# Will this change to a Trainium2 kernel pass its check?

The kernel runs 3 model parts in a row (fastc, vitl, phimoe) on the 8 cores of one Trainium2 chip. It is written with Tile and Bass and kept as a source tree under src/, which a build step joins into one file. The check builds it, runs it in the instruction-level simulator with the race detector on, and compares the outputs with a reference. The source before the change passes.

## The change

~~~diff
--- a/src/fastc/conv.py
+++ b/src/fastc/conv.py
@@ -1,10 +1,9 @@
 from src.common.consts import add_row
-from src.common.engines import section
+from src.common.engines import Banks, section
 from src.common.names import ACT, ALU
 from src.common.norms import Turner, in_turn
 from src.common.warm import keep_warm, stay_warm
 from src.fastc.config import EPS, GROUPS, HALO, ROWS, TAPS, WINDOW
-from src.fastc.ffn import add_bias
 def project(m, f, done, key, w, hT, order):
     nc, pe, dve, made = m.nc, m.pe, m.dve, []
     for g in range(GROUPS):
@@ -25,28 +24,30 @@
     for g in range(GROUPS if key == "b_pw2" else 0):
         done.at(out[g], f.norm.xn[g])
     return out
-def gated(m, f, g, hT):
+def gated(m, f, hT):
     nc, pe, act, dve = m.nc, m.pe, m.act, m.dve
-    (rows, at), first = f.row("b_pw1"), f.late.at["b_pw1"]
-    for bank, half in ((g, 1), (2 + g, 0)):
-        for t in range(4):
-            ps, c = m.arena.bank(bank)[:, t * ROWS : (t + 1) * ROWS], 512 * half + 128 * t
-            for n, k in enumerate(in_turn(4, g == 0)):
-                pe.wait(hT[k])
-                nc.tensor.matmul(ps, lhsT=f.pw1[:, k, c : c + 128], rhs=f.hT[:, g, k, :], start=n == 0, stop=False)
-            last = add_bias(m, ps, f.late.rows, first + 4 * half + t, ROWS)
-        ready = pe.did(last)
-        src = m.arena.bank(bank)[:, 0 : 4 * ROWS].rearrange("p (k t) -> p k t", t=ROWS)
-        if half:
-            act.wait(ready)
-            gate = act.did(nc.scalar.activation(out=f.gate[:, g, :, :], in_=src, func=ACT.Tanh, scale=0.5))
-        else:
-            dve.wait(ready, gate)
-            c = HALO + g * ROWS
-            made = dve.did(nc.vector.scalar_tensor_tensor(f.u[:, :, c : c + ROWS], f.gate[:, g, :, :], 1.0, src, ALU.add, ALU.mult))
+    gates, values, (rows, at) = Banks(m, (0, 1)), Banks(m, (2, 3)), f.row("b_pw1")
+    for t in range(4):
+        b = [gates.take(), values.take()]
+        ps = [m.arena.bank(i)[:, 0:WINDOW] for i in b]
+        nc.tensor.matmul(ps[1], lhsT=rows[:, t * 128 : t * 128 + 128], rhs=m.const.pick[:, at, 0:WINDOW], start=True, stop=False)
+        for j, c in ((0, 512 + t * 128), (1, t * 128)):
+            out = ps[j].rearrange("p (g t) -> p g t", g=GROUPS)
+            for n, k in enumerate(in_turn(4)):
+                pe.wait(hT[0][k], hT[1][k])
+                last = nc.tensor.matmul(out, lhsT=f.pw1[:, k, c : c + 128], rhs=f.hT[:, :, k, :], start=j == 0 and n == 0, stop=n == 3)
+            ready = pe.did(last)
+            if j == 0:
+                act.wait(ready)
+                gate = act.did(nc.scalar.activation(out=f.gate[:, t, :], in_=ps[0], func=ACT.Tanh, scale=0.5, bias=f.gate_bias(t)))
+                gates.give(b[0], gate)
+        dve.wait(ready, gate)
+        made = dve.did(nc.vector.scalar_tensor_tensor(f.u[:, t, HALO : HALO + WINDOW], f.gate[:, t, :], 1.0, ps[1], ALU.add, ALU.mult))
+        values.give(b[1], made)
     dve.wait(made)
-    c = WINDOW if g else HALO
-    return dve.did(nc.vector.tensor_scalar(f.u[:, :, c : c + HALO], f.u[:, :, c : c + HALO], f.mask[:, g : g + 1], None, ALU.mult))
+    for side, c in ((0, HALO), (1, WINDOW)):
+        made = dve.did(nc.vector.tensor_scalar(f.u[:, :, c : c + HALO], f.u[:, :, c : c + HALO], f.mask[:, side : side + 1], None, ALU.mult))
+    return made
 def conv(m, f):
     nc, pe, act, dve, pool, s = m.nc, m.pe, m.act, m.dve, m.pool, f.norm
     xn_block = lambda g: lambda k: s.xn[g][0:ROWS, 128 * k : 128 * k + 128]
@@ -60,12 +61,13 @@
         xn = project(m, f, done, "b_o", f.wo, turned_mix, in_turn(4))
         done.at(pe.now(), f.wo)
         keep_warm(m, 7)
+        hT = []
         for g in range(GROUPS):
             turner.flip(xn_block(g), 4, xn[g])
-            hT = turner.scaled(f.hT[:, g, :, :], 4, lambda k: f.cols("g_c", k), lambda k: f.cols("b_c", k), alone=g == 0)
-            made = gates = gated(m, f, g, hT)
-        tanh = act.now()
-        done.at(tanh, f.gate)
+            keep_warm(m, 3 if g else 6)
+            hT.append(turner.scaled(f.hT[:, g, :, :], 4, lambda k: f.cols("g_c", k), lambda k: f.cols("b_c", k), alone=g == 0))
+        made = gates = gated(m, f, hT)
+        done.at(act.now(), f.gate, m.arena.pairs[0])
         keep_warm(m, 2)
         pe.wait(made, zero)
         conved = []
@@ -80,15 +82,16 @@
         keep_warm(m, 4)
         def turned_dw(g):
             turner.flip(xn_block(g), 4, xn[g])
+            keep_warm(m, 2, 3)
             return turner.scaled(f.hT[:, g, :, :], 4, lambda k: f.cols("g_dw", k), lambda k: f.cols("b_dw", k), ACT.Silu)
         done.at(pe.now(), f.u)
-        done.at(gates, f.gate, f.u)
+        done.at(gates, f.gate, f.u, m.arena.pairs[1])
         pe.wait(xn[1])
         project(m, f, done, "b_pw2", f.pw2, turned_dw, range(4))
         done.at(pe.now(), f.hT)
         stay_warm(m, 7)
-        done.pe = [f.mix_got, m.const.ident, m.const.pick, f.rows, f.late.rows, f.pw1, f.diag, f.pw2, *m.arena.pairs[0:3]]
-        done.act = [f.late.cols, m.arena.pairs[0]]
-        done.dve = [f.x, *s.own(), *s.xn, f.late.cols, f.mask, m.arena.pairs[1]]
+        done.pe = [f.mix_got, m.const.ident, m.const.pick, f.rows, f.pw1, f.diag, f.pw2, *m.arena.pairs[0:3]]
+        done.act = [f.late.cols]
+        done.dve = [f.x, *s.own(), *s.xn, f.late.cols, f.mask]
         done.pool = [s.rstd, s.mv, m.const.half, f.u]
 
--- a/src/fastc/ffn.py
+++ b/src/fastc/ffn.py
@@ -2,55 +2,50 @@
 from src.common.engines import Banks, section
 from src.common.names import ACT, ALU
 from src.common.norms import Turner, in_turn
-from src.common.warm import stay_warm
+from src.common.warm import keep_warm
 from src.fastc.config import GROUPS, HIDDEN, ROWS
-TILES = 6
 def add_bias(m, out, rows, r, n):
     return m.nc.tensor.matmul(out, lhsT=rows[:, :], rhs=m.const.ident[:, r : r + 1].to_broadcast([128, n]), start=False, stop=True)
-def up_group(m, f, g, up, columns, key, hT, banks):
+def up_tiles(m, f, up, tag, hT, banks):
     nc, pe, act, ticks = m.nc, m.pe, m.act, []
-    for first in range(0, 16, TILES):
-        b, n = banks.take(), min(TILES, 16 - first)
-        for t in range(first, first + n):
-            ps = m.arena.bank(b)[:, (t - first) * ROWS : (t - first + 1) * ROWS]
-            for i, k in enumerate(in_turn(4, g == 0)):
-                pe.wait(hT[k])
-                nc.tensor.matmul(ps, lhsT=up[:, k, t * 128 : (t + 1) * 128], rhs=f.hT[:, g, k, :], start=i == 0, stop=False)
-            last = add_bias(m, ps, columns.rows, columns.at[key] + t, ROWS)
+    for t in range(16):
+        b = banks.take()
+        ps = m.arena.bank(b)[:, 0 : GROUPS * ROWS].rearrange("p (g t) -> p g t", g=GROUPS)
+        for i, k in enumerate(in_turn(4)):
+            pe.wait(hT[0][k], hT[1][k])
+            last = nc.tensor.matmul(ps, lhsT=up[:, k, t * 128 : (t + 1) * 128], rhs=f.hT[:, :, k, :], start=i == 0, stop=i == 3)
         act.wait(pe.did(last))
-        src, out = m.arena.bank(b)[:, 0 : n * ROWS], f.hid[:, g, first : first + n, :].rearrange("p k t -> p (k t)")
-        t = act.did(nc.scalar.activation(out=out, in_=src, func=ACT.Silu))
-        banks.give(b, t)
-        ticks += [t] * n
+        ticks.append(act.did(nc.scalar.activation(out=f.hid[:, :, t, :], in_=ps, func=ACT.Silu, bias=f.cols(f"b_{tag}up", t))))
+        banks.give(b, ticks[t])
     return ticks
-def ffn(m, f, x, tag, up, down, meanwhile, tail, now=(0, 1)):
+def ffn(m, f, x, tag, up, down, meanwhile, tail, warm, now=(0, 1)):
     nc, pe, act, s = m.nc, m.pe, m.act, f.norm
     rows, columns = 16 // len(down), f.early if tag == "f1" else f.late
     row, at = f.row("b_" + tag + "down")
     with section(m, "ffn_" + tag) as done:
         meanwhile.before()
-        turner, banks, hid = Turner(m, done, f.hT, ROWS), Banks(m, (0, 1, 2, 3)), []
+        turner, hT = Turner(m, done, f.hT, ROWS), []
         for g in range(GROUPS):
             turner.flip(lambda k: s.xn[g][0:ROWS, 128 * k : 128 * k + 128], 4)
             done.at(pe.now(), s.xn[g])
-            hT = turner.scaled(f.hT[:, g, :, :], 4, lambda k: f.cols("g_" + tag, k), lambda k: f.cols("b_" + tag, k), alone=g == 0)
-            if g == 0:
-                meanwhile.emit()
-            hid.append(up_group(m, f, g, up, columns, f"b_{tag}up", hT, banks))
-        meanwhile.later(hid[1][0])
+            keep_warm(m, 3 if g else warm, 3)
+            hT.append(turner.scaled(f.hT[:, g, :, :], 4, lambda k: f.cols("g_" + tag, k), lambda k: f.cols("b_" + tag, k), alone=g == 0))
+        meanwhile.emit()
+        hid = up_tiles(m, f, up, tag, hT, Banks(m, (0, 1, 2, 3)))
+        meanwhile.later(hid[1])
         done.at(pe.now(), f.hT, m.arena.pairs[0], m.arena.pairs[1])
         done.at(act.now(), m.arena.pairs[0], m.arena.pairs[1])
         for g in range(GROUPS):
             ps = m.arena.bank(4 + g)[0:ROWS, :]
             add_row(m, ps, row, at, ROWS)
             for k in range(16):
-                pe.wait(hid[g][k])
+                pe.wait(hid[k])
                 last = nc.tensor.matmul(ps, lhsT=f.hid[:, g, k, :], rhs=down[k // rows][:, k % rows, :], start=False, stop=k == 15)
             made = pe.did(last)
             if g in now:
                 join(m, f, done, x, g, made, tail)
         meanwhile.end()
-        done.pe += [up, *down, f.rows, columns.rows, m.const.ident, m.const.pick, f.hid, m.arena.pairs[2]]
+        done.pe += [up, *down, f.rows, m.const.ident, m.const.pick, f.hid, m.arena.pairs[2]]
         done.act += [columns.cols, f.hid]
         done.dve += [f.x, *s.own(), columns.cols]
         done.pool += [s.rstd, s.mv, m.const.half]
--- a/src/fastc/qkv.py
+++ b/src/fastc/qkv.py
@@ -3,6 +3,7 @@
 from src.common.exchange import swap
 from src.common.names import ACT, ALU
 from src.common.norms import Turner, in_turn
+from src.common.warm import keep_warm
 from src.fastc.config import GROUPS, HALO, OWN, OWN_ROWS, ROWS
 from src.fastc.ffn import add_bias
 HALF = OWN // 2
@@ -36,12 +37,13 @@
             sent[g, i] = dve.did(nc.vector.tensor_tensor(out, by_head(f.straight[:, i, :]), by_head(f.turned[:, i, :]), ALU.add))
         for g in range(GROUPS):
             turner.flip(lambda k: s.xn[g][0:ROWS, 128 * k : 128 * k + 128], 4)
+            keep_warm(m, 2 if g else 5, 4)
             hT = turner.scaled(f.hT[:, g, :, :], 4, lambda k: f.cols("g_a", k), lambda k: f.cols("b_a", k), alone=g == 0)
             project(g, 0, hT)
             project(g, 1, hT)
             rotate(g, 0)
             rotate(g, 1)
-        done.pe = [*s.xn, f.late.rows, m.const.ident, f.hT, f.wqk, f.rot, f.raw, *m.arena.pairs[0:2]]
+        done.pe = [*s.xn, f.late.rows, m.const.ident, m.const.pick, f.hT, f.wqk, f.rot, f.raw, *m.arena.pairs[0:3]]
         done.act = [f.raw, f.late.cols, m.arena.pairs[0]]
         done.dve = [f.late.cols, f.trigT, f.raw, f.straight, f.turned, f.qk, m.arena.pairs[1]]
 def values(m, f):
--- a/src/fastc/start.py
+++ b/src/fastc/start.py
@@ -90,7 +90,9 @@
             act.did(nc.scalar.copy(out=f.wqk[:, :, :, c, :], in_=w[:, :, :].rearrange("p k (h c) -> p k h c", c=64)))
     def end(self):
         m, f, nc, pe, act = self.m, self.f, self.m.nc, self.m.pe, self.m.act
-        f.late.turn(m, 0, line=act)
+        act.wait(f.late.turn(m, 0, line=act))
+        c = f.late.at["b_pw1"] + 4
+        act.did(nc.scalar.mul(f.late.cols[:, c : c + 4], f.late.cols[:, c : c + 4], 0.5))
         pe.wait(self.trig)
         for j in range(2):
             ps = m.arena.bank16(1)[:, j * OWN : (j + 1) * OWN]
--- a/src/fastc/state.py
+++ b/src/fastc/state.py
@@ -42,7 +42,7 @@
         self.rinv = at("fc_rinv", [ROWS, 4], F32, S + 28128)
         self.mix_send = at("fc_mix_send", [ROWS, 8, GROUPS, 64], BF16, MIX)
         self.mix_got = at("fc_mix_got", [ROWS, GROUPS, 512], BF16, MIX + 2048)
-        self.gate = at("fc_gate", [128, GROUPS, 4, ROWS], F32, S)
+        self.gate = at("fc_gate", [128, 4, WINDOW], F32, S)
         self.u = at("fc_u", [128, 4, 224], BF16, S + 2688)
         self.y0 = [at(f"fc_y0{j}", [ROWS, 512], BF16, S + 8192 + 1024 * j) for j in range(2)]
         self.cT = [at(f"fc_cT{j}", [128, 4, 80], BF16, MIX + 2112 + 640 * j) for j in range(2)]
@@ -58,6 +58,8 @@
     def qk_bias(self, h):
         c = self.late.n - 8 + h
         return self.late.cols[:, c : c + 1]
+    def gate_bias(self, t):
+        return self.cols("b_pw1", 4 + t)
     def row_in(self, key):
         p, c = self.row_at[key]
         return self.rows[p : p + 1, c, :]
--- a/src/schedule.py
+++ b/src/schedule.py
@@ -22,7 +22,7 @@
 from src.vitl.state import Vitl
 def fastc(m, f, v, h, stream):
     start(m, f, stream)
-    ffn(m, f, f.xin, "f1", f.f1up, f.f1down, Meanwhile(m, f), then_norm(m, f, EPS))
+    ffn(m, f, f.xin, "f1", f.f1up, f.f1down, Meanwhile(m, f), then_norm(m, f, EPS), 3)
     with opened(m, [f.qT[0:64, :], f.kT[0:64, :]], 2) as cc:
         queries_keys(m, f)
         cc.send(*to_heads(f))
@@ -38,7 +38,7 @@
     with opened(m, [c[:, :, :, :] for c in v.c_all], 2) as cc:
         conv(m, f)
         stream.start(10, 11)
-        ffn(m, f, f.x, "f2", f.f2up, f.f2down, Fold(m, v), then_out(m, f), now=(0,))
+        ffn(m, f, f.x, "f2", f.f2up, f.f2down, Fold(m, v), then_out(m, f), 9, now=(0,))
         turn_out(m, f, 0)
         cc.send(to_next(f, v, 0))
         second_group(m, f)
~~~

## Review

The change rewrites gated in conv.py, the FFN up projection, and the gate layout in state.py, and adds warm-up matmuls. This look asks how src/fastc/conv.py stands before the change, from its first line on.

~~~text
$ cat -n src/fastc/conv.py | sed -n '1,80p'
1	from src.common.consts import add_row
2	from src.common.engines import section
3	from src.common.names import ACT, ALU
4	from src.common.norms import Turner, in_turn
5	from src.common.warm import keep_warm, stay_warm
6	from src.fastc.config import EPS, GROUPS, HALO, ROWS, TAPS, WINDOW
7	from src.fastc.ffn import add_bias
8	def project(m, f, done, key, w, hT, order):
9	    nc, pe, dve, made = m.nc, m.pe, m.dve, []
10	    for g in range(GROUPS):
11	        add_row(m, m.arena.bank(4 + g)[0:ROWS, :], *f.row(key), ROWS)
12	    for g in range(GROUPS):
13	        ps, ticks = m.arena.bank(4 + g)[0:ROWS, :], hT(g)
14	        for n, k in enumerate(order):
15	            pe.wait(ticks[k])
16	            last = nc.tensor.matmul(ps, lhsT=f.hT[:, g, k, :], rhs=w[:, k, :], start=False, stop=n == 3)
17	        made.append(pe.did(last))
18	    def add(g):
19	        dve.wait(made[g])
20	        t = dve.did(nc.vector.tensor_tensor(f.x[:, g, :], m.arena.bank(4 + g)[0:ROWS, :], f.x[:, g, :], ALU.add))
21	        if key == "b_pw2":
22	            done.at(t, m.arena.pairs[2])
23	        return f.x[:, g, :], t
24	    out = f.norm.norm_both(m, [lambda: add(0), lambda: add(1)], EPS)
25	    for g in range(GROUPS if key == "b_pw2" else 0):
26	        done.at(out[g], f.norm.xn[g])
27	    return out
28	def gated(m, f, g, hT):
29	    nc, pe, act, dve = m.nc, m.pe, m.act, m.dve
30	    (rows, at), first = f.row("b_pw1"), f.late.at["b_pw1"]
31	    for bank, half in ((g, 1), (2 + g, 0)):
32	        for t in range(4):
33	            ps, c = m.arena.bank(bank)[:, t * ROWS : (t + 1) * ROWS], 512 * half + 128 * t
34	            for n, k in enumerate(in_turn(4, g == 0)):
35	                pe.wait(hT[k])
36	                nc.tensor.matmul(ps, lhsT=f.pw1[:, k, c : c + 128], rhs=f.hT[:, g, k, :], start=n == 0, stop=False)
37	            last = add_bias(m, ps, f.late.rows, first + 4 * half + t, ROWS)
38	        ready = pe.did(last)
39	        src = m.arena.bank(bank)[:, 0 : 4 * ROWS].rearrange("p (k t) -> p k t", t=ROWS)
40	        if half:
41	            act.wait(ready)
42	            gate = act.did(nc.scalar.activation(out=f.gate[:, g, :, :], in_=src, func=ACT.Tanh, scale=0.5))
43	        else:
44	            dve.wait(ready, gate)
45	            c = HALO + g * ROWS
46	            made = dve.did(nc.vector.scalar_tensor_tensor(f.u[:, :, c : c + ROWS], f.gate[:, g, :, :], 1.0, src, ALU.add, ALU.mult))
47	    dve.wait(made)
48	    c = WINDOW if g else HALO
49	    return dve.did(nc.vector.tensor_scalar(f.u[:, :, c : c + HALO], f.u[:, :, c : c + HALO], f.mask[:, g : g + 1], None, ALU.mult))
50	def conv(m, f):
51	    nc, pe, act, dve, pool, s = m.nc, m.pe, m.act, m.dve, m.pool, f.norm
52	    xn_block = lambda g: lambda k: s.xn[g][0:ROWS, 128 * k : 128 * k + 128]
53	    with section(m, "conv") as done:
54	        turner = Turner(m, done, f.hT, ROWS)
55	        for c in (slice(0, HALO), slice(HALO + WINDOW, 224)):
56	            zero = pool.did(nc.gpsimd.memset(f.u[:, :, c], 0.0))
57	        def turned_mix(g):
58	            turner.flip(lambda k: f.mix_got[:, g, 128 * k : 128 * k + 128], 4)
59	            return turner.plain(f.hT[:, g, :, :], 4)
60	        xn = project(m, f, done, "b_o", f.wo, turned_mix, in_turn(4))
61	        done.at(pe.now(), f.wo)
62	        keep_warm(m, 7)
63	        for g in range(GROUPS):
64	            turner.flip(xn_block(g), 4, xn[g])
65	            hT = turner.scaled(f.hT[:, g, :, :], 4, lambda k: f.cols("g_c", k), lambda k: f.cols("b_c", k), alone=g == 0)
66	            made = gates = gated(m, f, g, hT)
67	        tanh = act.now()
68	        done.at(tanh, f.gate)
69	        keep_warm(m, 2)
70	        pe.wait(made, zero)
71	        conved = []
72	        for g in range(GROUPS):
73	            for t in range(4):
74	                ps = m.arena.bank(4 + g)[:, t * 128 : t * 128 + 128]
75	                for j in range(TAPS):
76	                    c = g * ROWS + j
77	                    last = nc.tensor.matmul(ps, lhsT=f.u[:, t, c : c + 128], rhs=f.diag[:, t, j, :], start=j == 0, stop=j == TAPS - 1)
78	            conved.append((m.arena.bank(4 + g)[0:ROWS, :], pe.did(last)))
79	        xn = s.norm_both(m, [lambda: conved[0], lambda: conved[1]], EPS)
80	        keep_warm(m, 4)
~~~

Before the change gated ran once per group, on banks g and 2 + g, with bias by add_bias. This look asks which banks and waits keep_warm and stay_warm use, since the change inserts such calls with second arguments between transposes and their readers.

~~~text
$ cat -n src/common/warm.py | sed -n '1,60p'
1	def idle_matmul(m, out):
2	    pick = m.const.pick[:, :, :].rearrange("p j c -> p (j c)")
3	    return m.nc.tensor.matmul(out, lhsT=m.const.ident[:, :], rhs=pick[:, 0:512], start=True, stop=True)
4	def stay_warm(m, n, free=None):
5	    m.pe.wait(free)
6	    keep_warm(m, n - 1)
7	    m.pe.did(idle_matmul(m, m.arena.bank(0)))
8	def keep_warm(m, n, bank=0):
9	    for _ in range(n):
10	        idle_matmul(m, m.arena.bank(bank))
~~~

warm.py showed that idle_matmul writes columns of a bank with no wait of its own. This look asks how Turner.flip, plain and scaled in src/common/norms.py choose banks, and which ticks guard those banks between two transposes and their readers.

~~~text
$ cat -n src/common/norms.py | sed -n '1,80p'
1	from src.common.names import ACT, ALU, BF16, F32
2	class Norm:
3	    def __init__(self, m, name, rows, groups, width, offset, first=0):
4	        self.rows, self.groups, self.width, self.p = rows, groups, width, slice(first, first + rows)
5	        self.parts = max(1, width // 512)
6	        at = m.arena.at
7	        self.stats = at(name + "_stats", [128, groups, self.parts, 6], F32, offset)
8	        offset += (groups * self.parts * 24 + 31) // 32 * 32
9	        self.mv = at(name + "_mv", [128, groups, 2], F32, offset)
10	        self.rstd = at(name + "_rstd", [128, groups], F32, offset + 32)
11	        self.xn = [at(f"{name}_xn{g}", [128, width], BF16, offset + 64 + 2 * width * g) for g in range(groups)]
12	    def clear(self, m):
13	        return m.pool.did(m.nc.gpsimd.memset(self.mv[:, :, :], 1.0))
14	    def part(self, m, g, c, x, ready):
15	        m.dve.wait(ready)
16	        self.last = m.dve.did(m.nc.vector.bn_stats(out=self.stats[self.p, g, c, :], in_=x))
17	    def measure(self, m, g, eps):
18	        nc, dve, pool, p = m.nc, m.dve, m.pool, self.p
19	        dve.wait(self.last)
20	        dve.wait(dve.did(nc.vector.bn_aggr(out=self.mv[p, g, :], in_=self.stats[p, g, :, :])))
21	        pool.wait(dve.did(nc.vector.tensor_scalar(self.mv[p, g, 1:2], self.mv[p, g, 1:2], eps, None, ALU.add)))
22	        return pool.did(nc.gpsimd.tensor_tensor(self.rstd[:, g : g + 1], self.mv[:, g, 1:2], m.const.half[:, 0:1], ALU.pow))
23	    def rows_of(self, g):
24	        return self.mv[self.p, g, 0:1], self.rstd[self.p, g : g + 1]
25	    def apply(self, m, g, x, eps, root=None):
26	        m.dve.wait(root or self.measure(m, g, eps))
27	        return m.dve.did(m.nc.vector.tensor_scalar(self.xn[g][self.p, :], x, *self.rows_of(g), ALU.subtract, ALU.mult))
28	    def norm(self, m, g, x, eps, ready):
29	        self.part(m, g, 0, x, ready)
30	        return self.apply(m, g, x, eps)
31	    def norm_both(self, m, made, eps):
32	        x0, t = made[0]()
33	        self.part(m, 0, 0, x0, t)
34	        root = self.measure(m, 0, eps)
35	        x1, t1 = made[1]()
36	        first = self.apply(m, 0, x0, eps, root)
37	        self.part(m, 1, 0, x1, t1)
38	        return [first, self.apply(m, 1, x1, eps)]
39	    def own(self):
40	        return [self.stats, self.mv, self.rstd]
41	def in_turn(tiles, alone=False):
42	    half = tiles // 2
43	    return list(range(tiles)) if alone else [k for j in range(half) for k in (half + j, j)]
44	class Turner:
45	    def __init__(self, m, done, home, rows, p=None):
46	        self.m, self.done, self.home, self.rows, self.p, self.free = m, done, home, rows, p or slice(0, rows), [None, None]
47	    def flip(self, src, tiles, xn=None):
48	        m, half, ticks = self.m, tiles // 2, []
49	        for i in range(2):
50	            m.pe.wait(xn, self.free[i])
51	            for j in range(half):
52	                to = m.arena.bank16(6 + i)[:, j * self.rows : (j + 1) * self.rows]
53	                t = m.nc.tensor.transpose(to, src(i * half + j), m.const.ident[self.p, self.p])
54	            ticks.append(m.pe.did(t))
55	        self.flipped = ticks
56	        return ticks
57	    def _bank(self, i, half):
58	        return self.m.arena.bank16(6 + i)[:, 0 : half * self.rows].rearrange("p (k t) -> p k t", t=self.rows)
59	    def plain(self, out, tiles, cols=None):
60	        m, half, ticks, cols = self.m, tiles // 2, [], cols or slice(0, self.rows)
61	        for i, line in enumerate((m.act, m.dve)):
62	            line.wait(self.flipped[i])
63	            src, dst = self._bank(i, half)[:, :, cols], out[:, i * half : (i + 1) * half, :]
64	            self.free[i] = line.did(m.nc.scalar.copy(out=dst, in_=src) if i == 0 else m.nc.vector.tensor_copy(out=dst, in_=src))
65	            ticks += [self.free[i]] * half
66	            self.done.at(self.free[i], m.arena.pairs[3], self.home)
67	        return ticks
68	    def scaled(self, out, tiles, gain, bias, func=ACT.Identity, alone=False):
69	        m, half, ticks = self.m, tiles // 2, []
70	        for i in range(2):
71	            by_act = i == 0 or alone or func != ACT.Identity
72	            line = m.act if by_act else m.dve
73	            line.wait(self.flipped[i])
74	            for j in range(half):
75	                k, src = i * half + j, self._bank(i, half)[:, j, :]
76	                if by_act:
77	                    t = m.nc.scalar.activation(out=out[:, k, :], in_=src, func=func, scale=gain(k), bias=bias(k))
78	                else:
79	                    t = m.nc.vector.tensor_scalar(out[:, k, :], src, gain(k), bias(k), ALU.mult, ALU.add)
80	                ticks.append(line.did(t))
~~~

The changed gated takes and gives banks through Banks, and the conv section hands in done lists. This look asks how Banks, section, wait, did and now work in src/common/engines.py, and what a take waits for.

~~~text
$ cat -n src/common/engines.py | sed -n '1,80p'
1	from contextlib import contextmanager
2	class Line:
3	    def __init__(self, sem, engine):
4	        self.engine, self.sem, self.n, self.seen = engine, sem, 0, {}
5	    def did(self, ins):
6	        ins.then_inc(self.sem, 1)
7	        self.n += 1
8	        return self, self.n
9	    def wait(self, *ticks):
10	        for tick in ticks:
11	            if tick is None:
12	                continue
13	            line, n = tick
14	            if self.seen.get(line, 0) < n:
15	                self.engine.wait_ge(line.sem, n)
16	                self.seen[line] = n
17	    def now(self):
18	        return self, self.n
19	class Done:
20	    def __init__(self):
21	        self.pe, self.act, self.dve, self.pool, self.more = [], [], [], [], {}
22	    def at(self, tick, *tensors):
23	        line, n = tick
24	        self.more.setdefault((line.sem, n), []).extend(tensors)
25	@contextmanager
26	def section(m, name):
27	    lines = {"pe": m.pe, "act": m.act, "dve": m.dve, "pool": m.pool}
28	    for line in lines.values():
29	        line.n, line.seen = 0, {}
30	    done, table = Done(), {}
31	    with m.tc.tile_critical(name=name, done=table):
32	        yield done
33	        for key, line in lines.items():
34	            tensors = getattr(done, key)
35	            assert line.n > 0 or not tensors, (name, key)
36	            if line.n:
37	                table.setdefault((line.sem, line.n), []).extend(whole(t) for t in tensors)
38	        for key, tensors in done.more.items():
39	            table.setdefault(key, []).extend(whole(t) for t in tensors)
40	def whole(t):
41	    return t[(slice(None),) * len(t.shape)]
42	class Banks:
43	    def __init__(self, m, banks):
44	        self.m, self.banks, self.turn, self.free = m, banks, 0, {}
45	    def take(self):
46	        b = self.banks[self.turn % len(self.banks)]
47	        self.turn += 1
48	        self.m.pe.wait(self.free.get(b))
49	        return b
50	    def give(self, b, tick):
51	        self.free[b] = tick
~~~

Banks.take waits for the tick of the same bank only. One hazard: with gates on banks 0 and 1, keep_warm(m, 2) on bank 0 in conv follows the fourth tile, and its wait for the third tanh is unseen. Others: pick width, halved columns. This look asks how long the pick tile is and which column slice it offers, since the changed gated takes pick[:, at, 0:WINDOW] as a right side.

~~~text
$ cat -n src/common/consts.py | sed -n '1,60p'
1	from src.common.names import ALU, BF16, F32
2	WIDE = 168
3	class Consts:
4	    def __init__(self, m, offset):
5	        at = m.arena.at
6	        self.ident = at("ident", [128, 128], BF16, offset)
7	        self.minus = at("minus", [128, 128], BF16, offset + 256)
8	        self.pick = at("pick", [128, 4, WIDE], BF16, offset + 512)
9	        self.half = at("half", [128, 8], F32, offset + 512 + 8 * WIDE)
10	    def make(self, m):
11	        g, pool = m.nc.gpsimd, m.pool
12	        pool.wait(pool.did(g.memset(self.ident[:, :], 0.0)))
13	        first = pool.did(g.affine_select(out=self.ident[:, :], in_=self.ident[:, :], compare_op=ALU.not_equal, fill=1.0, base=0,
14	                                         pattern=[[-1, 128]], channel_multiplier=1))
15	        pool.did(g.memset(self.half[:, :], -0.5))
16	        pool.wait(pool.did(g.memset(self.pick[:, :, :], 0.0)))
17	        pool.did(g.affine_select(out=self.pick[:, :, :], in_=self.pick[:, :, :], compare_op=ALU.not_equal, fill=1.0, base=0,
18	                                 pattern=[[-32, 4], [0, WIDE]], channel_multiplier=1))
19	        pool.wait(first)
20	        pool.did(g.tensor_scalar(self.minus[:, :], self.ident[:, :], -1.0, None, ALU.mult))
21	    def all(self):
22	        return [self.ident, self.minus, self.pick, self.half]
23	def add_row(m, out, rows, j, n, first=True, last=False):
24	    return m.nc.tensor.matmul(out, lhsT=m.const.pick[:, j, 0:n], rhs=rows, start=first, stop=last)
~~~

WIDE is 168; the constants leave the per-kernel layout open. This look asks where src/fastc/state.py places gate, u, hT, hid, rows and columns, and what row, row_in and cols return for b_pw1.

~~~text
$ cat -n src/fastc/state.py | sed -n '1,80p'
1	from src.common.columns import Columns
2	from src.common.names import BF16, F32
3	from src.common.norms import Norm
4	from src.fastc.config import BCAST, BROW, COLS, DIAG, GROUPS, HALO, HT, MASK, MIX, NORM, OWN, ROWS, S, TAPS, TRIG, WINDOW, X
5	KEYS_EARLY = ["g_f1", "b_f1", "b_f1up"]
6	KEYS = ["g_a", "b_a", "g_c", "b_c", "b_pw1", "g_dw", "b_dw", "g_f2", "b_f2", "b_f2up"]
7	ROW_KEYS = ["b_f1down", "b_v", "b_o", "b_pw1", "b_pw2", "b_f2down"]
8	class Fastc:
9	    def __init__(self, m, stream):
10	        at, i = m.arena.at, m.ins
11	        v = lambda k: i["fastc_" + k]
12	        self.early = Columns(m, "fc_early", [(k, v(k)) for k in KEYS_EARLY], COLS)
13	        self.late = Columns(m, "fc", [(k, v(k)) for k in KEYS], COLS + 384, spare=8)
14	        self.taps = Columns(m, "fc_taps", [("taps", v("taps").rearrange("j f -> (j f)"))], COLS + 1024)
15	        self.rows = at("fc_rows", [128, 2, 512], BF16, BROW)
16	        self.row_at = {k: (32 * (j % 4), j // 4) for j, k in enumerate(ROW_KEYS)}
17	        self.bc = {k: at("fc_bc_" + k, [ROWS, 512], BF16, BCAST + 1024 * j) for j, k in enumerate(["g_out", "b_out"])}
18	        self.x = at("fc_x", [ROWS, GROUPS, 512], F32, X)
19	        self.norm = Norm(m, "fc_n", ROWS, GROUPS, 512, NORM)
20	        self.hT = at("fc_hT", [128, GROUPS, 4, ROWS], BF16, HT)
21	        self.diag = at("fc_diag", [128, 4, TAPS, 128], BF16, DIAG)
22	        self.angles = at("fc_angles", [80, 2, 2, 32], BF16, BCAST + 3072)
23	        self.trig = at("fc_trig", [80, 2, 2, 4, 32], BF16, BCAST + 2048)
24	        self.trigT = at("fc_trigT", [128, 2, OWN], BF16, TRIG)
25	        self.rot = at("fc_rot", [128, 128], BF16, TRIG + 640)
26	        self.mask = at("fc_mask", [128, 2], F32, MASK)
27	        self.xin = at("fc_xin", [ROWS, GROUPS, 512], BF16, S)
28	        self.hid = at("fc_hid", [128, GROUPS, 16, ROWS], BF16, S + 2048)
29	        self.raw = at("fc_raw", [128, 2, 320], BF16, S)
30	        self.straight = at("fc_straight", [128, 2, 2 * OWN], BF16, S + 2560)
31	        self.turned = at("fc_turned", [128, 2, 2 * OWN], BF16, S + 3840)
32	        self.wqk = at("fc_wqk", [128, 4, 8, 2, 64], BF16, S + 8192)
33	        self.qk = at("fc_qk", [128, 8, OWN], BF16, S + 16384)
34	        self.v = [at(f"fc_v{j}", [80, 8, 64], BF16, S + 18944 + 1024 * j) for j in range(2)]
35	        self.qT = at("fc_qT", [128, HALO + 1280 + HALO], BF16, S + 20992)
36	        self.kT = at("fc_kT", [128, 1280], BF16, S + 23584)
37	        self.V = at("fc_V", [128, 10, 66], BF16, S + 26144)
38	        self.rest = at("fc_rest", [128, 2, 128], BF16, S + 27488)
39	        self.PT = [at(f"fc_PT{j}", [128, 10 * WINDOW + 48], BF16, S + 3456 * j) for j in range(2)]
40	        self.part = at("fc_part", [128, 10, 2], F32, S + 28000)
41	        self.top = at("fc_top", [128, 10], BF16, S + 28096)
42	        self.rinv = at("fc_rinv", [ROWS, 4], F32, S + 28128)
43	        self.mix_send = at("fc_mix_send", [ROWS, 8, GROUPS, 64], BF16, MIX)
44	        self.mix_got = at("fc_mix_got", [ROWS, GROUPS, 512], BF16, MIX + 2048)
45	        self.gate = at("fc_gate", [128, GROUPS, 4, ROWS], F32, S)
46	        self.u = at("fc_u", [128, 4, 224], BF16, S + 2688)
47	        self.y0 = [at(f"fc_y0{j}", [ROWS, 512], BF16, S + 8192 + 1024 * j) for j in range(2)]
48	        self.cT = [at(f"fc_cT{j}", [128, 4, 80], BF16, MIX + 2112 + 640 * j) for j in range(2)]
49	        add = stream.add
50	        self.f1up = add("f1up", 0, 0, v("w_f1up"))
51	        self.f1down = [add(f"f1down{j}", 1, 4096 * j, v("w_f1down")[512 * j : 512 * j + 512, :]) for j in range(4)]
52	        self.wq, self.wk, self.wv, self.wo = (add("fc_w" + c, 2, 4096 * j, v("w_" + c)) for j, c in enumerate("qkvo"))
53	        self.pw1, self.pw2 = add("pw1", 3, 0, v("w_pw1")), add("pw2", 3, 8192, v("w_pw2"))
54	        self.f2up = add("f2up", 4, 0, v("w_f2up"))
55	        self.f2down = [add("f2down", 5, 0, v("w_f2down"))]
56	    def cols(self, key, k=0):
57	        return (self.early if key in KEYS_EARLY else self.late)(key, k)
58	    def qk_bias(self, h):
59	        c = self.late.n - 8 + h
60	        return self.late.cols[:, c : c + 1]
61	    def row_in(self, key):
62	        p, c = self.row_at[key]
63	        return self.rows[p : p + 1, c, :]
64	    def row(self, key):
65	        p, c = self.row_at[key]
66	        return self.rows[:, c, :], p // 32
~~~

b_pw1 lies at partition 96 with index 3, and gate keeps its offset S. The conv tail keeps keep_warm(m, 2) on bank 0 directly after gated, and gates.take at the fourth tile waits for the tick of bank 1 only. This look asks where lib/concourse speaks of race detection, so that the wait missing between the third tanh and the warm-up on bank 0 can be judged by its rule.

~~~text
$ grep -rnE 'race_detect|RaceDetect|class .*Race|[Dd]ata race|happens.before|vector.clock' lib/concourse
(library or docs, not printed)
~~~

The detector's stub is race_detector.pyi, pointed to by the search at lines 2 to 241. This look asks whether its text states that two accesses conflict when nothing orders them, and whether PSUM counts.

~~~text
$ cat -n lib/concourse/race_detector.pyi | sed -n '1,75p'
(library or docs, not printed)
~~~

PsumBankConflict is named in lines 44 to 49: it covers, among others, two engines whose accesses to the same PSUM bank fall in one quadrant of 32 partitions and are unordered; reads count and the bytes need not overlap. The bank 0 hazard falls under it. The halved columns remain: the state file showed late as a Columns object whose call gives the bias columns. This look asks what turn returns in src/common/columns.py, and which engine writes cols and from which bank.

~~~text
$ cat -n src/common/columns.py | sed -n '1,50p'
1	from src.common.names import BF16, F32
2	class Columns:
3	    def __init__(self, m, name, vectors, offset, spare=0):
4	        self.at, rows = {}, 0
5	        for key, v in vectors:
6	            self.at[key] = rows
7	            rows += v.shape[0] // 128
8	        rows += spare
9	        assert rows <= 128
10	        self.name, self.vectors, self.n = name, vectors, rows
11	        self.rows = m.arena.at(name + "_rows", [128, 128], BF16, offset)
12	        self.cols = m.arena.at(name + "_cols", [128, rows], F32, offset + 256)
13	    def load(self, m, done, queue, more=()):
14	        moves = [(self.rows[self.at[k] : self.at[k] + v.shape[0] // 128, :], v.rearrange("(k p) -> k p", p=128)) for k, v in self.vectors]
15	        sem = m.tc.alloc_semaphore("in_" + self.name)
16	        for out, src in [*moves, *more]:
17	            queue.dma_start(out=out, in_=src).then_inc(sem, 16)
18	        done.more[(sem, 16 * (len(moves) + len(more)))] = [self.rows]
19	    def turn(self, m, bank, scaled=(), line=None):
20	        out = m.arena.bank16(bank)[:, 0 : self.n]
21	        t = m.pe.did(m.nc.tensor.transpose(out, self.rows[0 : self.n, :], m.const.ident[0 : self.n, 0 : self.n]))
22	        if line is m.act:
23	            m.act.wait(t)
24	            return m.act.did(m.nc.scalar.copy(out=self.cols[:, :], in_=out))
25	        m.dve.wait(t)
26	        t = m.dve.did(m.nc.vector.tensor_copy(out=self.cols[:, :], in_=out))
27	        for key, k, n, factor in scaled:
28	            m.dve.wait(t)
29	            c = self.cols[:, self.at[key] + k : self.at[key] + k + n]
30	            t = m.dve.did(m.nc.vector.tensor_scalar(c, c, factor, None, m.alu.mult))
31	        return t
32	    def __call__(self, key, k=0):
33	        c = self.at[key] + k
34	        return self.cols[:, c : c + 1]
~~~

The values of WINDOW, which the changed gated uses as a slice width of pick, and of ROWS and HALO have not been printed. This look asks which values src/fastc/config.py gives them.

~~~text
$ grep -rnE 'WINDOW *=|ROWS *=|HALO.*=|OWN *=|WINDOW,.*=|early\.rows|late\.rows' src/fastc
src/fastc/config.py:2:OWN, HALO = 160, 4
src/fastc/config.py:4:WINDOW = ROWS * GROUPS
src/fastc/config.py:5:OWN_ROWS = (slice(HALO, ROWS), slice(0, ROWS - HALO))
src/fastc/start.py:25:    f.late.load(m, done, q, [(f.late.rows[r : r + 8, 64 * c : 64 * c + 64], i["fastc_b_" + k].rearrange("(h e) -> h e", e=64)) for c, k in enumerate("qk")])
src/fastc/start.py:42:        for t in (f.early.rows[:, :], f.late.rows[:, :], f.rows[:, :, :]):
src/fastc/start.py:44:        done.at((m.dve, 1), f.early.rows)
src/fastc/start.py:45:        done.dve = [f.rows, f.late.rows]
src/fastc/start.py:104:        done.pe += [f.taps.rows, f.late.rows, f.trig]
src/fastc/final.py:25:        own = slice(HALO, ROWS) if g == 0 else slice(0, ROWS - HALO)
src/fastc/conv.py:37:            last = add_bias(m, ps, f.late.rows, first + 4 * half + t, ROWS)
src/fastc/conv.py:90:        done.pe = [f.mix_got, m.const.ident, m.const.pick, f.rows, f.late.rows, f.pw1, f.diag, f.pw2, *m.arena.pairs[0:3]]
src/fastc/qkv.py:21:                last = add_bias(m, ps, f.late.rows, first + 4 * i + a, HALF)
src/fastc/qkv.py:44:        done.pe = [*s.xn, f.late.rows, m.const.ident, f.hT, f.wqk, f.rot, f.raw, *m.arena.pairs[0:2]]
src/fastc/qkv.py:61:    return (swap(f.qT[0:64, HALO : HALO + 1280].rearrange("p (r t) -> p r t", t=OWN), f.qk[0:64, :, :], "R p S t -> S p R t"),
~~~

The config lines gave OWN 160 and HALO 4. Settled in the lines read: the tanh of the third tile on bank 0 and keep_warm(m, 2) have no wait between them. Does the detector report the bank 0 pair?

## Verdict

1. The change makes gated process four tiles over both groups, gates on banks 0 and 1, values on banks 2 and 3; keep_warm(m, 2) on bank 0 still precedes pe.wait(made, zero) (conv.py 69-70).
2. Before, bank 0 held the gates of group 0. PE's waits on hT of group 1 used ACT ticks later than that tanh (norms.py 70-80), so bank 0 was free.
3. Now tile 2 takes bank 0 again. Tile 3 waits only for the tanh of tile 1 on bank 1 and the DVE result of tile 1 on bank 3 (engines.py 45-49). The hT ticks precede every tanh. PE thus reaches keep_warm without a wait for the tanh of tile 2, and idle_matmul carries none (warm.py 1-10). ACT reads and PE writes bank 0 unordered.
4. The detector reports such pairs as PsumBankConflict (race_detector.pyi 44-49).
5. Closed: WINDOW is 2 * (80 + 4) = 168, equal to WIDE; gate takes 4 * 168 * 4 = 2688 bytes, ending where u starts. Columns are halved after their copy's tick. Bank 3 in turned_dw follows pe.wait(made).
6. The risk that weighs most is step 3: data race.

Forecast: data race.

## The check

~~~text
tile_stack_fastc_vitl_phimoe.py: 35 modules, 1507 lines
E   concourse.bass_interp.WorkerRaceCondition: Worker process crashed during simulation: 1 (exit code 1), 2 (exit code 1), 3 (exit code 1), 4 (exit code 1), 5 (exit code 1), 6 (exit code 1), 7 (exit code 1), 8 (exit code 1)
E   Worker 1 raised bass_rust.PsumBankConflict: PSUM bank conflict (core 0): PE WRITE(banks01) and the earlier Activation READ(banks01) both use PSUM bank 0, partitions 0-31, and nothing orders them: the earlier instruction is Activation instruction #109 and engine PE is only synchronized with Activation instructions through #108. Two engines may not access one 2048-byte PSUM bank within the same 32-partition quadrant at the same time, reads included and whether or not their bytes overlap (here partitions 0-127 on Activation and 0-127 on PE): the bank is one single-ported RAM per partition and the hardware does not arbitrate. On trn2 the NEFF runs to completion and NRT reports TRAINIUM_NC_ERROR_TYPE_PSUM_COLLISION (NRT_EXEC_COMPLETED_WITH_ERR, code 1004), a colliding read can return corrupted data and a colliding Activation or DVE write is mostly dropped; measured for every pairing of a PE write, an Activation read or write and a DVE read or write in one block, clean across quadrants and across banks. Order the two with a semaphore wait, or put them on different banks. (neuron-cc's s
E   Prior Instruction I-1619 : ACT Activation wait:S[did_pe]>=133 out=[dt.float32@timed_kernel/fc_gate_144_set+336:[[672, 128], [1, 168]]] in=[dt.float32@banks01_set:[[1024, 128], [1, 168]], dt.float32@timed_kernel/fc_cols_105_set+22:[[64, 128], [1, 1]], 0.5, 0] func=ActivationFunctionType.Tanh  update:S[did_act]++1 layer=timed_kernel
E   Current Instruction I-1646 :  PE Matmult out=[dt.float32@banks01_set:[[1024, 128], [1, 512]]] in=[dt.bfloat16@timed_kernel/pick_96_set:[[672, 128], [1, 512]], dt.bfloat16@timed_kernel/ident_94_set:[[128, 128], [1, 128]]] start_tensor_calc=True stop_tensor_calc=True tile_size=(128, 128) tile_position=(0, 0)  layer=timed_kernel
E   Prior READ AP: PhysicalAccessPattern(ap=[[1024, 128], [1, 168]], offset=0, dtype=dt.float32, dynamic_ap_info=None, memref='banks01', memsetref='banks01_set', shape_register=None, bass_ap=None)
E   Current WRITE AP: PhysicalAccessPattern(ap=[[1024, 128], [1, 512]], offset=0, dtype=dt.float32, dynamic_ap_info=None, memref='banks01', memsetref='banks01_set', shape_register=None, bass_ap=None)
E   Prior Instruction Traceback:
E     File "test_sim_stack_fastc_vitl_phimoe.py", line 1161, in test_tile_stack_fastc_vitl_phimoe
E       _rtest()
E     File "test_sim_stack_fastc_vitl_phimoe.py", line 867, in test_tile_stack_fastc_vitl_phimoe
E       _ret = tile_stack_fastc_vitl_phimoe_kernel(tc, ins, outs)
E     File "src/main.py:12, in tile_stack_fastc_vitl_phimoe_kernel
E       schedule__run(common_machine__Machine(tc, ins, outs))
E     File "src/schedule.py:81, in schedule__run
E       schedule__fastc(m, f, v, h, stream)
E     File "src/schedule.py:39, in schedule__fastc
E       fastc_conv__conv(m, f)
E     File "src/fastc/conv.py:69, in fastc_conv__conv
E       made = gates = fastc_conv__gated(m, f, hT)
E     File "src/fastc/conv.py:42, in fastc_conv__gated
E       gate = act.did(nc.scalar.activation(out=f.gate[:, t, :], in_=ps[0], func=common_names__ACT.Tanh, scale=0.5, bias=f.gate_bias(t)))
E   Current Instruction Traceback:
E     File "test_sim_stack_fastc_vitl_phimoe.py", line 1161, in test_tile_stack_fastc_vitl_phimoe
E       _rtest()
E     File "test_sim_stack_fastc_vitl_phimoe.py", line 867, in test_tile_stack_fastc_vitl_phimoe
E       _ret = tile_stack_fastc_vitl_phimoe_kernel(tc, ins, outs)
E     File "src/main.py:12, in tile_stack_fastc_vitl_phimoe_kernel
E       schedule__run(common_machine__Machine(tc, ins, outs))
E     File "src/schedule.py:81, in schedule__run
E       schedule__fastc(m, f, v, h, stream)
E     File "src/schedule.py:39, in schedule__fastc
E       fastc_conv__conv(m, f)
E     File "src/fastc/conv.py:71, in fastc_conv__conv
E       common_warm__keep_warm(m, 2)
E     File "src/common/warm.py:10, in common_warm__keep_warm
E       common_warm__idle_matmul(m, m.arena.bank(bank))
E     File "src/common/warm.py:3, in common_warm__idle_matmul
E       return m.nc.tensor.matmul(out, lhsT=m.const.ident[:, :], rhs=pick[:, 0:512], start=True, stop=True)
E   (The other workers' errors are in this exception's `raised`, and on stderr.)
1 failed
~~~

## Finding the cause

The detector reports the bank 0 pair: Activation #109, the tanh of conv.py line 42, against the write of line 71, with PE synchronized through #108. This look asks for the lines round both, and which waits PE has met on the readers of bank 4 before line 71, as a bank that could take the warm-up.

~~~text
$ cat -n src/fastc/conv.py | sed -n '27,97p'
27	def gated(m, f, hT):
28	    nc, pe, act, dve = m.nc, m.pe, m.act, m.dve
29	    gates, values, (rows, at) = Banks(m, (0, 1)), Banks(m, (2, 3)), f.row("b_pw1")
30	    for t in range(4):
31	        b = [gates.take(), values.take()]
32	        ps = [m.arena.bank(i)[:, 0:WINDOW] for i in b]
33	        nc.tensor.matmul(ps[1], lhsT=rows[:, t * 128 : t * 128 + 128], rhs=m.const.pick[:, at, 0:WINDOW], start=True, stop=False)
34	        for j, c in ((0, 512 + t * 128), (1, t * 128)):
35	            out = ps[j].rearrange("p (g t) -> p g t", g=GROUPS)
36	            for n, k in enumerate(in_turn(4)):
37	                pe.wait(hT[0][k], hT[1][k])
38	                last = nc.tensor.matmul(out, lhsT=f.pw1[:, k, c : c + 128], rhs=f.hT[:, :, k, :], start=j == 0 and n == 0, stop=n == 3)
39	            ready = pe.did(last)
40	            if j == 0:
41	                act.wait(ready)
42	                gate = act.did(nc.scalar.activation(out=f.gate[:, t, :], in_=ps[0], func=ACT.Tanh, scale=0.5, bias=f.gate_bias(t)))
43	                gates.give(b[0], gate)
44	        dve.wait(ready, gate)
45	        made = dve.did(nc.vector.scalar_tensor_tensor(f.u[:, t, HALO : HALO + WINDOW], f.gate[:, t, :], 1.0, ps[1], ALU.add, ALU.mult))
46	        values.give(b[1], made)
47	    dve.wait(made)
48	    for side, c in ((0, HALO), (1, WINDOW)):
49	        made = dve.did(nc.vector.tensor_scalar(f.u[:, :, c : c + HALO], f.u[:, :, c : c + HALO], f.mask[:, side : side + 1], None, ALU.mult))
50	    return made
51	def conv(m, f):
52	    nc, pe, act, dve, pool, s = m.nc, m.pe, m.act, m.dve, m.pool, f.norm
53	    xn_block = lambda g: lambda k: s.xn[g][0:ROWS, 128 * k : 128 * k + 128]
54	    with section(m, "conv") as done:
55	        turner = Turner(m, done, f.hT, ROWS)
56	        for c in (slice(0, HALO), slice(HALO + WINDOW, 224)):
57	            zero = pool.did(nc.gpsimd.memset(f.u[:, :, c], 0.0))
58	        def turned_mix(g):
59	            turner.flip(lambda k: f.mix_got[:, g, 128 * k : 128 * k + 128], 4)
60	            return turner.plain(f.hT[:, g, :, :], 4)
61	        xn = project(m, f, done, "b_o", f.wo, turned_mix, in_turn(4))
62	        done.at(pe.now(), f.wo)
63	        keep_warm(m, 7)
64	        hT = []
65	        for g in range(GROUPS):
66	            turner.flip(xn_block(g), 4, xn[g])
67	            keep_warm(m, 3 if g else 6)
68	            hT.append(turner.scaled(f.hT[:, g, :, :], 4, lambda k: f.cols("g_c", k), lambda k: f.cols("b_c", k), alone=g == 0))
69	        made = gates = gated(m, f, hT)
70	        done.at(act.now(), f.gate, m.arena.pairs[0])
71	        keep_warm(m, 2)
72	        pe.wait(made, zero)
73	        conved = []
74	        for g in range(GROUPS):
75	            for t in range(4):
76	                ps = m.arena.bank(4 + g)[:, t * 128 : t * 128 + 128]
77	                for j in range(TAPS):
78	                    c = g * ROWS + j
79	                    last = nc.tensor.matmul(ps, lhsT=f.u[:, t, c : c + 128], rhs=f.diag[:, t, j, :], start=j == 0, stop=j == TAPS - 1)
80	            conved.append((m.arena.bank(4 + g)[0:ROWS, :], pe.did(last)))
81	        xn = s.norm_both(m, [lambda: conved[0], lambda: conved[1]], EPS)
82	        keep_warm(m, 4)
83	        def turned_dw(g):
84	            turner.flip(xn_block(g), 4, xn[g])
85	            keep_warm(m, 2, 3)
86	            return turner.scaled(f.hT[:, g, :, :], 4, lambda k: f.cols("g_dw", k), lambda k: f.cols("b_dw", k), ACT.Silu)
87	        done.at(pe.now(), f.u)
88	        done.at(gates, f.gate, f.u, m.arena.pairs[1])
89	        pe.wait(xn[1])
90	        project(m, f, done, "b_pw2", f.pw2, turned_dw, range(4))
91	        done.at(pe.now(), f.hT)
92	        stay_warm(m, 7)
93	        done.pe = [f.mix_got, m.const.ident, m.const.pick, f.rows, f.pw1, f.diag, f.pw2, *m.arena.pairs[0:3]]
94	        done.act = [f.late.cols]
95	        done.dve = [f.x, *s.own(), *s.xn, f.late.cols, f.mask]
96	        done.pool = [s.rstd, s.mv, m.const.half, f.u]
~~~

Those lines show line 66 waiting for xn[g], the DVE ticks that norm_both makes after both adds have read banks 4 and 5; conv writes bank 4 again from line 76 on, by PE. This patch puts the two idle matmuls of line 71 on bank 4. Does the check then pass without another conflict?

PsumBankConflict on bank 0: the earlier read is Activation #109, the tanh of conv.py line 42, and the write is idle_matmul from keep_warm(m, 2) at line 71; PE had waited for Activation through #108. The changed gated alternates gates on banks 0 and 1 (line 29). Tile 2 takes bank 0 after the tanh of tile 0, tile 3 takes bank 1 after the tanh of tile 1, so no take awaits the tanh of tile 2. The wait for made stands at line 72, after the warm-up. Before the change, the waits on group 1's hT covered bank 0. Bank 4 is free: line 66 waited for xn, made after both adds.

~~~diff
--- a/src/fastc/conv.py
+++ b/src/fastc/conv.py
@@ -68,7 +68,7 @@
             hT.append(turner.scaled(f.hT[:, g, :, :], 4, lambda k: f.cols("g_c", k), lambda k: f.cols("b_c", k), alone=g == 0))
         made = gates = gated(m, f, hT)
         done.at(act.now(), f.gate, m.arena.pairs[0])
-        keep_warm(m, 2)
+        keep_warm(m, 2, 4)
         pe.wait(made, zero)
         conved = []
         for g in range(GROUPS):
~~~

The conflict on bank 0 should go, since bank 4 has PE as its next writer and its DVE readers precede xn. The kernel likely passes; the remaining doubt is early.rows, left out of done in ffn_f1, which likely costs a drain and a warning.

~~~text
tile_stack_fastc_vitl_phimoe.py: 35 modules, 1507 lines
Relative error of output 0 in the simulator: 3.694e-03
Relative error of output 1 in the simulator: 4.542e-03
Relative error of output 2 in the simulator: 5.460e-03
1 passed
~~~

## Why

In src/fastc/conv.py the changed gated alternates its gates between banks 0 and 1. For tile 3, PE waits for the tanh and the DVE result of tile 1; neither covers the tanh of tile 2, which reads bank 0. keep_warm(m, 2) then writes bank 0 ahead of pe.wait(made, zero). The first run reported PsumBankConflict between that write and Activation #109, whose output offset 336 is tile 2 of fc_gate, with PE synchronized through #108. With these two idle matmuls on bank 4 as the sole edit, the check passed.

To carry away: the warm-up matmuls right after gated failed on a bank whose last tanh PE had not waited for, and held, before the change and in the version that passed, on a bank whose earlier readers PE's waits already covered.

Read before the verdict: src/fastc/conv.py:1-80, src/common/warm.py:1-60, src/common/norms.py:1-80, src/common/engines.py:1-80, src/common/consts.py:1-60, src/fastc/state.py:1-80, lib/concourse/race_detector.pyi:1-75, src/common/columns.py:1-50.
